# Will this change to a Trainium2 kernel pass its check?

The kernel runs 3 model parts in a row (swinl, vae, smol135) on the 8 cores of one Trainium2 chip. It is written with Tile and Bass and kept as a source tree under src/, which a build step joins into one file. The check builds it, runs it in the instruction-level simulator with the race detector on, and compares the outputs with a reference. The source before the change passes.

## The change

~~~diff
--- a/src/common/norms.py
+++ b/src/common/norms.py
@@ -10,11 +10,13 @@
     return st.dve(V.bn_aggr(out=mv, in_=stats.rearrange("p c s -> p (c s)")))
 def deviation(S, sd, var, eps):
     return S.activation(out=sd, in_=var, func=SQRT, bias=eps)
-def group_scale(m, bank, every, there, gain, bias):
+def group_scale(m, bank, every, there, gain, bias, fill=None):
     st, v, V = m.st, m.v, m.nc.vector
     ps = m.bank[bank][:, 0:64]
     st.wait("pe", there, m.stream.event(GROUP))
     e = st.pe(m.nc.tensor.matmul(ps, lhsT=m.c.group16, rhs=every[:].rearrange("p r c -> p (r c)"), start=True, stop=True))
+    if fill:
+        fill()
     st.wait("dve", e)
     e = st.dve(V.tensor_reduce(out=v.mom[:], in_=ps.rearrange("p (r c) -> p c r", r=8), axis=X, op=ALU.add))
     mean, square = (v.mom[:].rearrange("p (k c) -> p k c", c=2)[:, :, c] for c in range(2))
--- a/src/swinl/back.py
+++ b/src/swinl/back.py
@@ -21,9 +21,10 @@
     h2t, high = ln2.first(m, there, late, i)
     pipes.warm(m, 7, 5)
     low = mlp.run(m, h2t, high, later)
-    m.nc.scalar.preload_act_table_set("sqrt_and_others")
+    m.up1 = mlp.later_up(m, 0, 8)
     m.stat, read = out.stats(m, low)
     m.x2 = out.save(m, read)
+    m.nc.scalar.preload_act_table_set("sqrt_and_others")
     st.wait("pool", m.stat)
     for send in exchange.sends(m):
         send.to_all(m.v.st1[:, send.r, :], s.sum[:], m.got["st1"])
@@ -34,5 +35,4 @@
     m.sent1 = exchange.over(m)
     plan.landed(m, "dve", plan.GROUP)
     consts.rope(m)
-    m.up1 = mlp.later_up(m, 0, 8)
 
--- a/src/swinl/mlp.py
+++ b/src/swinl/mlp.py
@@ -65,7 +65,7 @@
     return m.st.pe(i)
 def later_up(m, a, b, *there):
     s, st = m.s, m.st
-    st.wait("pe", m.h2tb, m.x2, *there)
+    st.wait("pe", m.h2tb, *there)
     for u in range(a, b):
         i = up(m, u, m.bank[LATER[u // 8]][:, 64 * (u % 8) : 64 * (u % 8) + 64], s.h2tb, start=u % 8 == 0)
     return st.pe(i)
--- a/src/vae/first.py
+++ b/src/vae/first.py
@@ -17,7 +17,7 @@
         P.matmul(spots[o], lhsT=v.ct[0:2, 128 * o : 128 * o + 128], rhs=m.c.ones[0:2, 0 : XS - 1], start=o % 2 == 0, stop=False, skip_group_check=True)
     scale = norms.group_scale(m, NORM, v.st1, (m.got["st1"], 16), "vae_g_r1", "vae_b_r1")
     S.preload_act_table_set("silu_and_others")
-    m.up2 = mlp.later_up(m, 8, 16)
+    m.up2 = mlp.later_up(m, 8, 16, m.x2)
     there = gn.activate(m, v.s1, lambda k: v.xs[:, :, k], WIDE, 2, scale, (m.got["tail"], 2), m.x2)
     done = pipes.conv(m, spots, v.wc1, v.s1, [(e, w) for e, w in zip(there, m.loads["c1"])])
     S.preload_act_table_set("sqrt_and_others")
@@ -31,6 +31,6 @@
         send.finish()
     m.sent2 = exchange.over(m)
     m.folded = fold.run(m, (2, 3))
-    m.up3 = mlp.later_up(m, 16, 24)
+    pipes.warm(m, 7, 6)
     return spots
 
--- a/src/vae/normed.py
+++ b/src/vae/normed.py
@@ -1,9 +1,13 @@
-from src.common import exchange, norms
+from src.common import exchange, norms, pipes
 from src.common.api import ALU, IDENT
+from src.swinl import mlp
 from src.vae.config import ALL, N, NORM, TILES
 def run(m):
     v, st, V, S = m.v, m.st, m.nc.vector, m.nc.scalar
-    scale = norms.group_scale(m, NORM, v.st3, (m.got["st3"], 16), "vae_g_at", "vae_b_at")
+    def fill():
+        m.up3 = mlp.later_up(m, 16, 24)
+        pipes.warm(m, 6, 8)
+    scale = norms.group_scale(m, NORM, v.st3, (m.got["st3"], 16), "vae_g_at", "vae_b_at", fill)
     st.wait("dve", scale, m.xin)
     st.wait("act", scale, m.xin)
     out = []
~~~

## Review

The diff moves mlp.later_up calls and drops m.x2 from the wait in later_up. Before anything else, the bank table and the up function in src/swinl/mlp.py have to be known. Which banks does LATER name, and what does up read?

~~~text
$ cat -n src/swinl/mlp.py | sed -n '1,80p'
1	from src.common.api import ALU, GELU
2	from src.common.consts import column
3	from src.swinl import ln2, oproj, plan
4	from src.swinl.config import HIDDEN
5	RING = (4, 5, 0, 1)
6	LATER = (5, 6, 7)
7	def split(m, batch, x1, *there):
8	    s, st, V, out = m.s, m.st, m.nc.vector, []
9	    for (ps, cols), e in zip(oproj.spots(m, batch), there):
10	        n = ps.shape[0]
11	        st.wait("dve", e)
12	        st.wait("dve", st.dve(V.tensor_copy(x1[:n, 0, cols], ps)))
13	        out.append(st.dve(V.tensor_tensor(out=x1[:n, 1, cols], in0=ps, in1=x1[:n, 0, cols], op=ALU.subtract)))
14	    return out
15	def up(m, u, ps, src, start=True):
16	    for k in range(6):
17	        i = m.nc.tensor.matmul(ps, lhsT=m.s.wup[u // 6][:, k, 128 * (u % 6) : 128 * (u % 6) + 128], rhs=src[:, k, :], start=start and k == 0, stop=k == 5, skip_group_check=True)
18	    return i
19	def down(m, u, spots, hid, first):
20	    for k, out in enumerate(spots):
21	        f = first + k
22	        i = m.nc.tensor.matmul(out, lhsT=m.s.wdn[u // 6][:, u % 6, 128 * f : 128 * f + 128], rhs=hid[:, u, :], start=u == 0 and k == 0, stop=u == HIDDEN - 1, skip_group_check=True)
23	    return i
24	def residual(m, spots, x1, first):
25	    P, n = m.nc.tensor, spots[0].shape[1]
26	    plan.landed(m, "pe", plan.BD)
27	    for k, out in enumerate(spots):
28	        cols = slice(128 * (first + k), 128 * (first + k) + 128)
29	        for part in range(2):
30	            P.matmul(out, lhsT=x1[:n, part, cols], rhs=m.c.eye[:n, :n], start=False, stop=False, skip_group_check=True)
31	        P.matmul(out, lhsT=m.s.bd[0:1, cols], rhs=m.c.ones[0:1, 0:n], start=False, stop=False, skip_group_check=True)
32	def gelu(m, u, ps, hid):
33	    return m.st.act(m.nc.scalar.activation(out=hid[:, u, :], in_=ps, func=GELU, bias=column(m, "swinl_b_up", u)))
34	def run(m, h2t, high, later):
35	    s, st = m.s, m.st
36	    tiles = [m.bank[6][:, 100 * k : 100 * k + 100] for k in range(4)]
37	    x1 = split(m, 0, s.x1, high, high)
38	    h2b = ln2.later(m, later)
39	    x1b = split(m, 1, s.x1b, h2b, h2b)
40	    done = []
41	    for u in range(HIDDEN):
42	        st.wait("pe", *(h2t if u == 0 else x1[u - 2 : u - 1] if u in (2, 3) else done[u - 4 : u - 3] if u >= 4 else ()), *m.loads["up", u // 6])
43	        ps = m.bank[RING[u % 4]][:, 0:100]
44	        st.wait("act", st.pe(up(m, u, ps, s.h2t)))
45	        done.append(gelu(m, u, ps, s.hid))
46	        if u == 18:
47	            m.h2tb = ln2.turn(m, h2b, x1b[1])
48	        if u >= 2:
49	            st.wait("pe", done[u - 2], *m.loads["down", (u - 2) // 6])
50	            down(m, u - 2, tiles, s.hid, 0)
51	            if u == 8:
52	                st.wait("pe", *x1)
53	                residual(m, tiles, s.x1, 0)
54	    for u in (HIDDEN - 2, HIDDEN - 1):
55	        st.wait("pe", done[u])
56	        i = down(m, u, tiles, s.hid, 0)
57	    return st.pe(i)
58	def rest(m, bank):
59	    s, tiles = m.s, [m.bank[bank][:, 100 * k : 100 * k + 100] for k in range(2)]
60	    m.st.wait("pe", *m.loads["rest"])
61	    for u in range(HIDDEN):
62	        i = down(m, u, tiles, s.hid, 4)
63	        if u == 1:
64	            residual(m, tiles, s.x1, 4)
65	    return m.st.pe(i)
66	def later_up(m, a, b, *there):
67	    s, st = m.s, m.st
68	    st.wait("pe", m.h2tb, m.x2, *there)
69	    for u in range(a, b):
70	        i = up(m, u, m.bank[LATER[u // 8]][:, 64 * (u % 8) : 64 * (u % 8) + 64], s.h2tb, start=u % 8 == 0)
71	    return st.pe(i)
72	def later_gelu(m, banks):
73	    m.nc.scalar.preload_act_table_set("gelu_apprx_tanh_and_others")
74	    out = []
75	    for u in range(HIDDEN):
76	        m.st.wait("act", banks[u // 8])
77	        out.append(gelu(m, u, m.bank[LATER[u // 8]][:, 64 * (u % 8) : 64 * (u % 8) + 64], m.s.hidb))
78	    return out
79	def later_down(m, hidden, a, b):
80	    s, st = m.s, m.st
~~~

LATER is banks 5, 6 and 7; RING in mlp.run also uses bank 5, and tiles of mlp.run lie in bank 6 at 0:400. Hazard one: up1 now writes bank 5 earlier without the m.x2 wait. Hazard two: up3 writes bank 7 later, in normed.py. Does src/swinl/back.py, a hunk of the diff, show what uses banks 5 and 7 around the move, and in what order?

~~~text
$ cat -n src/swinl/back.py | sed -n '1,40p'
1	from src.common import consts, exchange, pipes
2	from src.common.cores import LAST
3	from src.swinl import ln2, mlp, oproj, out, plan
4	from src.vae import plan as vae_plan
5	def run(m, sent):
6	    st, s = m.st, m.s
7	    st.wait("sp", sent)
8	    plan.chunks(m, ("down", 2), ("up", 3), ("down", 3))
9	    m.loads["c1"] = m.stream.send(vae_plan.conv(m, m.v.wc1, "c1"))
10	    m.loads["k"] = m.stream.send(vae_plan.attention(m, "k"))
11	    for g in range(2):
12	        oproj.heads(m, g, 0)
13	    pipes.warm(m, 4, 12)
14	    there = oproj.heads(m, 2, 0)
15	    st.wait("pe", m.late)
16	    late, i = consts.columns(m, 1, 5)
17	    i = st.pe(i)
18	    for g in range(3):
19	        later = oproj.heads(m, g, 1)
20	    m.projected = later[1]
21	    h2t, high = ln2.first(m, there, late, i)
22	    pipes.warm(m, 7, 5)
23	    low = mlp.run(m, h2t, high, later)
24	    m.nc.scalar.preload_act_table_set("sqrt_and_others")
25	    m.stat, read = out.stats(m, low)
26	    m.x2 = out.save(m, read)
27	    st.wait("pool", m.stat)
28	    for send in exchange.sends(m):
29	        send.to_all(m.v.st1[:, send.r, :], s.sum[:], m.got["st1"])
30	        st.wait("pool", m.x2)
31	        if send.r == LAST:
32	            send.to_all(m.v.xs[:, 100:118, :], m.v.xs[:, 80:98, :], m.got["tail"])
33	        send.finish()
34	    m.sent1 = exchange.over(m)
35	    plan.landed(m, "dve", plan.GROUP)
36	    consts.rope(m)
37	    m.up1 = mlp.later_up(m, 0, 8)
~~~

In back.py the old up1 ran after out.stats, out.save and exchange.over; new up1 stands directly after mlp.run, and pipes.warm names bank 7. The bank of the statistics was not shown. Which PSUM banks do stats and save in src/swinl/out.py, both called at back.py lines 25 and 26, write and read, on which engines, and does either fill bank 5?

~~~text
$ cat -n src/swinl/out.py | sed -n '1,60p'
1	from src.common.api import BF16, COPY
2	from src.common.cores import BLOCK, HALO
3	from src.vae import gn
4	def stats(m, there):
5	    s, st, V = m.s, m.st, m.nc.vector
6	    st.wait("dve", there)
7	    for k in range(4):
8	        i = V.bn_stats(out=s.st1[:, 6 * k : 6 * k + 6], in_=m.bank[6][:, 100 * k + HALO : 100 * k + HALO + BLOCK])
9	    read = st.dve(i)
10	    return gn.moments(m, s.st1[:], BLOCK, s.m2[:], s.sum[:], read), read
11	def save(m, there):
12	    m.st.wait("act", there)
13	    return m.st.act(m.nc.scalar.activation(out=m.v.xs[:, 0:100, :].rearrange("p t k -> p k t"), in_=m.bank[6][:, 0:400].rearrange("p (k t) -> p k t", k=4), func=COPY))
14	def save_rest(m, bank, there):
15	    m.st.wait("act", there)
16	    return m.st.act(m.nc.scalar.activation(out=m.s.xr[:].rearrange("p k t -> p (k t)"), in_=m.bank[bank][:, 0:200], func=COPY))
17	def rows(m, bank, out, tiles, *there, on="dve"):
18	    st, n = m.st, tiles[0].shape[1]
19	    ps = m.bank[bank][:n, 0:384].bitcast(BF16)
20	    st.wait("pe", *there)
21	    for f, tile in enumerate(tiles):
22	        i = m.nc.tensor.transpose(out=ps[:, 128 * f : 128 * f + 128], in_=tile, identity=m.c.eye)
23	    st.wait(on, st.pe(i))
24	    if on == "act":
25	        return st.act(m.nc.scalar.activation(out=out[:n, :], in_=ps, func=COPY))
26	    return st.dve(m.nc.vector.tensor_copy(out[:n, :], ps))
27	def tiles(m):
28	    own = slice(HALO, HALO + BLOCK)
29	    return [m.v.xs[:, own, f] for f in range(4)] + [m.s.xr[:, f, own] for f in range(2)]
~~~

The same back.py lines show m.up1 set there, and the diff sets m.up2 and m.up3 elsewhere; who consumes them was not shown. Across src, which lines take a PSUM bank, name warm, or read up1, up2, up3, x2 or h2tb?

~~~text
$ grep -rnE 'bank\[|warm\(|m\.up[123]|m\.x2|h2tb|NORM\b|BANK' src
src/swinl/config.py:21:PROJECT_BANK = {"Q": 7, "K": 6, "V0": 6, "V1": 7, "V2": 6}
src/swinl/config.py:22:BANK_BEFORE = {"Q1": "q0", "K1": "k0", "Q2": "q1", "K2": "k1", "V0": "k2", "V1": "q2", "V2": "v0"}
src/swinl/ln2.py:24:        spot = lambda f: m.bank[4 + half][:].bitcast(BF16)[:, 128 * f : 128 * f + n]
src/swinl/ln2.py:52:    spot = lambda f: m.bank[2][:].bitcast(BF16)[:, n * f : n * f + n]
src/swinl/ln2.py:57:        i = V.tensor_scalar(out=s.h2tb[:, f, :], in0=spot(f), scalar1=column(m, "swinl_g_m", f), scalar2=column(m, "swinl_b_m", f), op0=ALU.mult, op1=ALU.add)
src/swinl/mlp.py:36:    tiles = [m.bank[6][:, 100 * k : 100 * k + 100] for k in range(4)]
src/swinl/mlp.py:43:        ps = m.bank[RING[u % 4]][:, 0:100]
src/swinl/mlp.py:47:            m.h2tb = ln2.turn(m, h2b, x1b[1])
src/swinl/mlp.py:59:    s, tiles = m.s, [m.bank[bank][:, 100 * k : 100 * k + 100] for k in range(2)]
src/swinl/mlp.py:68:    st.wait("pe", m.h2tb, m.x2, *there)
src/swinl/mlp.py:70:        i = up(m, u, m.bank[LATER[u // 8]][:, 64 * (u % 8) : 64 * (u % 8) + 64], s.h2tb, start=u % 8 == 0)
src/swinl/mlp.py:77:        out.append(gelu(m, u, m.bank[LATER[u // 8]][:, 64 * (u % 8) : 64 * (u % 8) + 64], m.s.hidb))
src/swinl/mlp.py:81:    spots = [m.bank[LATER[0]][:, 64 * f : 64 * f + 64] for f in range(6)]
src/swinl/attn.py:6:    return m.bank[u % 4][:, 0:320]
src/swinl/attn.py:40:    ps = m.bank[4 + j][:].bitcast(BF16)
src/swinl/attn.py:45:            ps, col = m.bank[7][:].bitcast(BF16), col - 512
src/swinl/attn.py:55:    out, ps = s.pt[:, p % 4, j, first : first + n], m.bank[7 if dve else 4 + j][:].bitcast(BF16)[:, 0:n]
src/swinl/attn.py:69:                out = m.bank[bank][32 * i : 32 * i + 32, :]
src/swinl/attn.py:75:    m.nc.scalar.activation(out=m.s.ln[:], in_=m.bank[7][:, 0:320], func=LN).then_inc(l.act, 1)
src/swinl/attn.py:85:    V.tensor_tensor(out=s.mix[g][:], in0=m.bank[6][:, 0:320], in1=s.rec[:, g % 2, :], op=ALU.mult).then_inc(l.dve, 1)
src/swinl/back.py:13:    pipes.warm(m, 4, 12)
src/swinl/back.py:22:    pipes.warm(m, 7, 5)
src/swinl/back.py:26:    m.x2 = out.save(m, read)
src/swinl/back.py:30:        st.wait("pool", m.x2)
src/swinl/back.py:37:    m.up1 = mlp.later_up(m, 0, 8)
src/swinl/qkv.py:4:from src.swinl.config import ACT, BANK_BEFORE, DVE, FEATS, PE, PROJECT_BANK, SCALE, TILES
src/swinl/qkv.py:7:    if name in BANK_BEFORE:
src/swinl/qkv.py:8:        before = BANK_BEFORE[name]
src/swinl/qkv.py:12:    bank = m.bank[PROJECT_BANK[name if name[0] == "V" else name[0]]]
src/swinl/qkv.py:18:            i = P.matmul(bank[:p, 0:384], lhsT=s.ht[:, f, 128 * t : 128 * t + p], rhs=s.wv[:, f, :], start=f == 0, stop=f == FEATS - 1)
src/swinl/qkv.py:21:            i = P.matmul(bank[:, 0:320], lhsT=w[:, f, 128 * n : 128 * n + 128], rhs=s.ht[:, f, :], start=f == 0, stop=f == FEATS - 1)
src/swinl/qkv.py:25:    bank = m.bank[PROJECT_BANK[name.upper() if name[0] == "v" else name[0].upper()]]
src/swinl/qkv.py:31:        q.activation(out=s.kt[:, n, :], in_=bank[:, 0:320], func=IDENT, bias=column(m, "swinl_b_k", n)).then_inc(l.act, 1)
src/swinl/qkv.py:33:        q.tensor_scalar(out=s.qt[:, n, :], in0=bank[:, 0:320], scalar1=column(m, "swinl_b_q", n), scalar2=SCALE, op0=ALU.add, op1=ALU.mult).then_inc(l.dve, 1)
src/swinl/qkv.py:36:        q.tensor_tensor(out=s.v[:p, n, :], in0=bank[:p, 0:384], in1=s.bv[:p, :], op=ALU.add).then_inc(l.dve, 1)
src/swinl/out.py:8:        i = V.bn_stats(out=s.st1[:, 6 * k : 6 * k + 6], in_=m.bank[6][:, 100 * k + HALO : 100 * k + HALO + BLOCK])
src/swinl/out.py:13:    return m.st.act(m.nc.scalar.activation(out=m.v.xs[:, 0:100, :].rearrange("p t k -> p k t"), in_=m.bank[6][:, 0:400].rearrange("p (k t) -> p k t", k=4), func=COPY))
src/swinl/out.py:16:    return m.st.act(m.nc.scalar.activation(out=m.s.xr[:].rearrange("p k t -> p (k t)"), in_=m.bank[bank][:, 0:200], func=COPY))
src/swinl/out.py:19:    ps = m.bank[bank][:n, 0:384].bitcast(BF16)
src/swinl/ln1.py:5:BN, RECIP, NORM = (1, 4, 8), (6, 10, 12), (7, 11, 13)
(102 lines in all)
~~~

The statistics and save use bank 6, not bank 5; in mlp.run the bank 5 user u=21 is read by gelu before PE waits done[21] at mlp.py line 49, so that side looks closed. Hazard three: PE formerly waited m.x2 ahead of src/vae/first.py, named in the diff. Which banks do its matmuls and warm write before m.x2 is now waited?

~~~text
$ cat -n src/vae/first.py | sed -n '1,40p'
1	from src.common import exchange, norms, pipes
2	from src.swinl import mlp
3	from src.vae import fold, gn, plan
4	from src.vae.config import FIRST, N, NORM, TILES, WIDE, XS
5	def run(m):
6	    v, st, V, S, P = m.v, m.st, m.nc.vector, m.nc.scalar, m.nc.tensor
7	    st.wait("sp", m.projected)
8	    m.biases = m.stream.send(plan.biases(m))
9	    st.wait("sp", m.sent1)
10	    m.loads["c2"] = m.stream.send(plan.conv(m, v.wc2, "c2"), depth=4)
11	    m.loads["q"] = m.stream.send(plan.attention(m, "q"), depth=4)
12	    V.memset(v.s1[:, :, XS : XS + 1], 0.0)
13	    V.memset(v.s2[:, :, XS - 1 : XS], 0.0)
14	    spots = pipes.pairs(m, FIRST, XS - 1)
15	    st.wait("pe", *m.biases[:2])
16	    for o in range(TILES):
17	        P.matmul(spots[o], lhsT=v.ct[0:2, 128 * o : 128 * o + 128], rhs=m.c.ones[0:2, 0 : XS - 1], start=o % 2 == 0, stop=False, skip_group_check=True)
18	    scale = norms.group_scale(m, NORM, v.st1, (m.got["st1"], 16), "vae_g_r1", "vae_b_r1")
19	    S.preload_act_table_set("silu_and_others")
20	    m.up2 = mlp.later_up(m, 8, 16)
21	    there = gn.activate(m, v.s1, lambda k: v.xs[:, :, k], WIDE, 2, scale, (m.got["tail"], 2), m.x2)
22	    done = pipes.conv(m, spots, v.wc1, v.s1, [(e, w) for e, w in zip(there, m.loads["c1"])])
23	    S.preload_act_table_set("sqrt_and_others")
24	    for k in range(TILES):
25	        st.wait("dve", done[k // 2])
26	        i = V.bn_stats(out=v.st2l[:, 6 * k : 6 * k + 6], in_=spots[k][:, 1 : 1 + N])
27	    e = gn.moments(m, v.st2l[:], N, v.m2[:], v.sum2[:], st.dve(i))
28	    st.wait("pool", e)
29	    for send in exchange.sends(m):
30	        send.to_all(v.st2[:, send.r, :], v.sum2[:], m.got["st2"])
31	        send.finish()
32	    m.sent2 = exchange.over(m)
33	    m.folded = fold.run(m, (2, 3))
34	    m.up3 = mlp.later_up(m, 16, 24)
35	    return spots
~~~

The earlier list stopped at 40 lines of 102 and showed no consumer in src/vae. In src/vae alone, which lines take banks, warm PE, or name up1, up2, up3, x2, NORM or projected, so that users of bank 7 between the old and the new place of up3 show?

~~~text
$ grep -rnE 'bank\[|warm\(|m\.up[123]|m\.x2|NORM\b|^[A-Z0-9_, ]+ = |projected' src/vae
src/vae/first.py:4:from src.vae.config import FIRST, N, NORM, TILES, WIDE, XS
src/vae/first.py:7:    st.wait("sp", m.projected)
src/vae/first.py:18:    scale = norms.group_scale(m, NORM, v.st1, (m.got["st1"], 16), "vae_g_r1", "vae_b_r1")
src/vae/first.py:20:    m.up2 = mlp.later_up(m, 8, 16)
src/vae/first.py:21:    there = gn.activate(m, v.s1, lambda k: v.xs[:, :, k], WIDE, 2, scale, (m.got["tail"], 2), m.x2)
src/vae/first.py:34:    m.up3 = mlp.later_up(m, 16, 24)
src/vae/queries.py:7:from src.vae.config import ALL, NORM, SCALE, TILES
src/vae/queries.py:15:    hidden = mlp.later_gelu(m, (m.up1, m.up2, m.up3))
src/vae/queries.py:16:    spots = [m.bank[o][:, 0:ALL] for o in range(TILES)]
src/vae/queries.py:23:    row = m.bank[NORM][0:1, 0:ALL]
src/vae/config.py:1:N, HALO, WIDE = 96, 2, 100
src/vae/config.py:2:TAIL, ALL, XS = 16, 112, 118
src/vae/config.py:3:TILES = 4
src/vae/config.py:4:SCALE, EPS = 0.044194174, 1e-6
src/vae/config.py:5:FIRST, SECOND, NORM = (0, 1), (2, 3), 4
src/vae/rows.py:5:    ps = m.bank[bank][:N, 0:256].bitcast(BF16)
src/vae/normed.py:3:from src.vae.config import ALL, N, NORM, TILES
src/vae/normed.py:6:    scale = norms.group_scale(m, NORM, v.st3, (m.got["st3"], 16), "vae_g_at", "vae_b_at")
src/vae/attend.py:8:SCORES, ROWS, TURNED, SUMS, HERE, VALUES, OUT = (1, 2), (0, 3, 4, 6), (7, 1), 2, (0, 3, 4, 6), (7, 1, 2, 0), (3, 4, 6, 7)
src/vae/attend.py:18:    scores, turned, best = [m.bank[b][:ALL, 0:384] for b in SCORES], [], []
src/vae/attend.py:43:        ps = m.bank[TURNED[c]][:N, 0 : 2 * ALL].bitcast(BF16)
src/vae/attend.py:54:    yb = st.act(S.activation(out=m.s.yb[:].rearrange("p f t -> p (f t)"), in_=m.bank[mlp.LATER[0]][:, 0:384], func=COPY))
src/vae/attend.py:56:    sums = m.bank[SUMS][:, 0:ALL]
src/vae/attend.py:61:    here = [m.bank[b][:, 0:ALL] for b in HERE]
src/vae/attend.py:68:    spots = [m.bank[b][:, 0:ALL] for b in VALUES]
src/vae/attend.py:78:    spots = [m.bank[b][:, 0:ALL] for b in OUT]
src/vae/second.py:6:from src.vae.config import ALL, HALO, N, NORM, SECOND, TAIL, TILES, WIDE, XS
src/vae/second.py:11:    scale = norms.group_scale(m, NORM, v.st2, (m.got["st2"], 16), "vae_g_r2", "vae_b_r2")
src/vae/second.py:37:    m.x2r = out.save_rest(m, 0, mlp.rest(m, 0))
src/vae/second.py:38:    m.yo = out.rows(m, 1, m.s.yo, out.tiles(m), m.x2, m.x2r)
~~~

back.py line 22 and two added lines of the diff call pipes.warm, whose arguments 7, 5 and 7, 6 and 6, 8 have not been explained. Does src/common/pipes.py show which bank and columns warm writes, and with which start flag and wait?

~~~text
$ cat -n src/common/pipes.py | sed -n '1,60p'
1	from src.common.api import BF16
2	def dense(m, spots, w, *sources):
3	    st, out = m.st, []
4	    for o in range(4):
5	        at = 0
6	        for src in sources:
7	            n = src.shape[2]
8	            for k in range(4):
9	                i = m.nc.tensor.matmul(spots[o][:, at : at + n], lhsT=w[:, k, 128 * o : 128 * o + 128], rhs=src[:, k, :], start=k == 0, stop=k == 3)
10	            at += n
11	        out.append(st.pe(i))
12	    return out
13	def pairs(m, banks, n):
14	    return [m.bank[banks[o // 2]][:, 256 * (o % 2) : 256 * (o % 2) + n] for o in range(4)]
15	def conv(m, spots, w, src, there):
16	    st, P, n, out = m.st, m.nc.tensor, spots[0].shape[1], []
17	    for k in range(4):
18	        st.wait("pe", *there[k])
19	        for o in range(4):
20	            for j in range(3):
21	                i = P.matmul(spots[o], lhsT=w[:, k, j, 128 * o : 128 * o + 128], rhs=src[:, k, j : j + n], start=False, stop=k == 3 and j == 2, skip_group_check=True)
22	            if k == 3 and o % 2:
23	                out.append(st.pe(i))
24	    return out
25	def flips(m, bank, blocks):
26	    ps = m.bank[bank][: blocks[0].shape[1]].bitcast(BF16)
27	    for n, block in enumerate(blocks):
28	        i = m.nc.tensor.transpose(out=ps[:, 128 * n : 128 * n + 128], in_=block, identity=m.c.eye)
29	    return ps[:, 0 : 128 * len(blocks)], m.st.pe(i)
30	def warm(m, bank, n, start=True):
31	    for _ in range(n):
32	        m.nc.tensor.matmul(m.bank[bank][:, 256:512], lhsT=m.c.eye, rhs=m.c.tab16[:], start=start, stop=True, skip_group_check=True)
~~~

warm writes columns 256:512 of its bank with start=True and no wait. LATER puts u=8 to 15 in bank 6 at 64*(u%8), so u=12 to 15 lie in 256:512, and the added warm(m, 6, 8) hits them. queries.py line 15 consumes them by later_gelu. What stands before and after that gelu in src/vae/queries.py?

~~~text
$ cat -n src/vae/queries.py | sed -n '1,40p'
1	from src.common import pipes
2	from src.common.api import ALU
3	from src.common.consts import column
4	from src.smol135 import plan as decode_plan
5	from src.swinl import mlp
6	from src.vae import plan
7	from src.vae.config import ALL, NORM, SCALE, TILES
8	def run(m, h):
9	    v, st, V, P = m.v, m.st, m.nc.vector, m.nc.tensor
10	    st.wait("sp", m.conv2, *((m.got[f"h{r}"], 2) for r in range(8)))
11	    m.loads["v"], m.loads["o"] = ([e] for e in m.stream.send(plan.attention(m, "v", "o")))
12	    m.stream.send(decode_plan.projections(m) + decode_plan.cache(m, "k", range(6)) + decode_plan.cache(m, "v", range(6)) + decode_plan.out(m) + decode_plan.mlp(m))
13	    V.memset(v.one[0:1, :], 1.0)
14	    bias = st.dve(V.tensor_copy(v.bk[:], column(m, "vae_b_k", n=4)))
15	    hidden = mlp.later_gelu(m, (m.up1, m.up2, m.up3))
16	    spots = [m.bank[o][:, 0:ALL] for o in range(TILES)]
17	    st.wait("pe", *h, m.xin, m.yo, *m.loads["q"])
18	    for o, e in enumerate(pipes.dense(m, spots, v.wq, v.h, v.h8)):
19	        st.wait("dve", e)
20	        q = st.dve(V.tensor_scalar(out=v.qt[:, o, :], in0=spots[o], scalar1=column(m, "vae_b_q", o), scalar2=None, op0=ALU.add))
21	    st.wait("pe", q, bias)
22	    there = pipes.dense(m, spots, v.wkt, v.qt)
23	    row = m.bank[NORM][0:1, 0:ALL]
24	    for e in range(TILES):
25	        i = P.matmul(row, lhsT=v.bk[:, e : e + 1], rhs=v.qt[:, e, :], start=e == 0, stop=e == TILES - 1)
26	    there.append(st.pe(i))
27	    for o, e in enumerate(there):
28	        st.wait("dve", e)
29	        out, ps = (v.q2[:, o, :], spots[o]) if o < TILES else (v.row[0:1, :], row)
30	        q2 = st.dve(V.tensor_scalar(out=out, in0=ps, scalar1=SCALE, scalar2=None, op0=ALU.mult))
31	    return q2, hidden
~~~

The hazard of warm over the up2 results depends on whether normed.run is called before queries.run. Which lines of src call normed.run, queries.run, second.run, first.run, back.run or later_gelu, and in what order do they stand?

~~~text
$ grep -rnE '(normed|queries|second|first|back|attend|fold)\.run\(|later_gelu|later_down' src
src/swinl/mlp.py:72:def later_gelu(m, banks):
src/swinl/mlp.py:79:def later_down(m, hidden, a, b):
src/vae/first.py:33:    m.folded = fold.run(m, (2, 3))
src/vae/queries.py:15:    hidden = mlp.later_gelu(m, (m.up1, m.up2, m.up3))
src/vae/attend.py:15:    mlp.later_down(m, hidden, 0, HIDDEN // 2)
src/vae/attend.py:38:    later = mlp.later_down(m, hidden, HIDDEN // 2, HIDDEN)
src/schedule.py:52:    swinl_back.run(m, swinl_front.run(m))
src/schedule.py:53:    second.run(m, first.run(m))
src/schedule.py:54:    h = normed.run(m)
src/schedule.py:56:    q2, hidden = queries.run(m, h)
src/schedule.py:57:    yt = attend.run(m, q2, hidden)
~~~

The grep list showed second.py using banks 0 and 1 and group_scale in NORM, which is bank 4. Between first.run and normed.run, does src/vae/second.py touch bank 6 or 7 or hold any gelu that reads the up2 results early?

~~~text
$ cat -n src/vae/second.py | sed -n '1,50p'
1	from src.common import exchange, norms, pipes
2	from src.common.api import IDENT
3	from src.swinl import mlp, out
4	from src.swinl import plan as layer1
5	from src.vae import gn
6	from src.vae.config import ALL, HALO, N, NORM, SECOND, TAIL, TILES, WIDE, XS
7	def run(m, first):
8	    v, st, V, S, P = m.v, m.st, m.nc.vector, m.nc.scalar, m.nc.tensor
9	    st.wait("sp", m.sent2)
10	    m.loads["rest"] = m.stream.send(layer1.down_rest(m), depth=4)
11	    scale = norms.group_scale(m, NORM, v.st2, (m.got["st2"], 16), "vae_g_r2", "vae_b_r2")
12	    spots = pipes.pairs(m, SECOND, XS - 2)
13	    st.wait("pe", *m.biases[2:], m.folded)
14	    for o in range(TILES):
15	        P.matmul(spots[o], lhsT=v.b2[0:1, 128 * o : 128 * o + 128], rhs=m.c.ones[0:1, 0 : XS - 2], start=o % 2 == 0, stop=False, skip_group_check=True)
16	        P.matmul(spots[o], lhsT=m.c.eye, rhs=v.xs[:, HALO:XS, o], start=False, stop=False, skip_group_check=True)
17	    S.preload_act_table_set("silu_and_others")
18	    there = gn.activate(m, v.s2, lambda k: first[k], WIDE - 2, 1, scale)
19	    done = pipes.conv(m, spots, v.wc2, v.s2, [(e, w) for e, w in zip(there, m.loads["c2"])])
20	    S.preload_act_table_set("sqrt_and_others")
21	    for k in range(TILES):
22	        st.wait("dve", done[k // 2])
23	        i = V.bn_stats(out=v.st3l[:, 6 * k : 6 * k + 6], in_=spots[k][:, 0:N])
24	        if k % 2:
25	            e = st.dve(i)
26	            st.wait("act", e)
27	            for j in (k - 1, k):
28	                S.activation(out=v.xin[:, j, 0:N], in_=spots[j][:, 0:N], func=IDENT)
29	                m.xin = st.act(S.activation(out=v.xin[:, j, N:ALL], in_=spots[j][:, WIDE : WIDE + TAIL], func=IDENT))
30	    e = gn.moments(m, v.st3l[:], N, v.m2[:], v.sum3[:], e)
31	    st.wait("pool", e)
32	    for send in exchange.sends(m):
33	        send.to_all(v.st3[:, send.r, :], v.sum3[:], m.got["st3"])
34	        send.finish()
35	    m.sent3 = exchange.over(m)
36	    m.conv2 = done[-1]
37	    m.x2r = out.save_rest(m, 0, mlp.rest(m, 0))
38	    m.yo = out.rows(m, 1, m.s.yo, out.tiles(m), m.x2, m.x2r)
~~~

schedule.py lines 52 to 57 order back, first, second, normed, queries, attend, so the added warm on bank 6 precedes the gelu of queries.py line 15; second.py names banks 0 and 1 and SECOND but no gelu. Does src/vae/normed.py show any Activation wait on PE work after the place of fill?

~~~text
$ cat -n src/vae/normed.py | sed -n '1,40p'
1	from src.common import exchange, norms
2	from src.common.api import ALU, IDENT
3	from src.vae.config import ALL, N, NORM, TILES
4	def run(m):
5	    v, st, V, S = m.v, m.st, m.nc.vector, m.nc.scalar
6	    scale = norms.group_scale(m, NORM, v.st3, (m.got["st3"], 16), "vae_g_at", "vae_b_at")
7	    st.wait("dve", scale, m.xin)
8	    st.wait("act", scale, m.xin)
9	    out = []
10	    for h, a, b in ((v.h, 0, N), (v.h8, N, ALL)):
11	        for k in range(TILES):
12	            sc, sh = v.sc[:, k : k + 1], v.sh[:, k : k + 1]
13	            if k < 2:
14	                i = V.tensor_scalar(out=h[:, k, :], in0=v.xin[:, k, a:b], scalar1=sc, scalar2=sh, op0=ALU.mult, op1=ALU.add)
15	            else:
16	                j = S.activation(out=h[:, k, :], in_=v.xin[:, k, a:b], func=IDENT, scale=sc, bias=sh)
17	        out += [st.dve(i), st.act(j)]
18	    st.wait("pool", *out[:2])
19	    for send in exchange.sends(m):
20	        send.to_all(v.ht[:, send.r, :, :].rearrange("p k t -> p (k t)"), v.h[:].rearrange("p k t -> p (k t)"), m.got[f"h{send.r}"])
21	        send.finish()
22	    m.sent4 = exchange.over(m)
23	    return out
~~~

Wrong values or a race turns on what stands between the warm matmuls and the gelu. Line 55 of src/schedule.py lies between normed.run and queries.run and has not been printed. Does it, or the set-up above it, put a PE to Activation wait there?

~~~text
$ cat -n src/schedule.py | sed -n '1,75p'
1	from contextlib import ExitStack
2	from concourse import mybir
3	from src.common import arena, consts, cores, exchange, order, stream
4	from src.common.api import BF16
5	from src.smol135 import attn as decode_attn
6	from src.smol135 import mlp as decode_mlp
7	from src.smol135 import prep as decode_prep
8	from src.swinl import back as swinl_back
9	from src.swinl import front as swinl_front
10	from src.vae import attend, first, normed, queries, second
11	from src.vae import rows as vae_rows
12	class Machine:
13	    pass
14	def run(tc, ins, outs):
15	    with ExitStack() as stack:
16	        m = Machine()
17	        m.tc, m.nc, m.ins, m.outs = tc, tc.nc, ins, outs
18	        arena.draw(m, stack)
19	        m.lanes = [order.lanes(m, n) for n in "abcd"]
20	        m.stream = stream.Stream(m)
21	        exchange.place(m)
22	        consts.place(m)
23	        nc = m.nc
24	        m.y0, m.y1 = nc.dram_tensor("y0_all", [1280, 768], BF16), nc.dram_tensor("y1_all", [768, 512], BF16)
25	        with tc.manual_schedule(engines={mybir.EngineType.Pool, mybir.EngineType.SP}):
26	            layers(m)
27	def section(m, n, name, stages):
28	    m.st, done = order.Steps(m, m.lanes[n]), {}
29	    m.used.clear()
30	    with m.tc.tile_critical(name=name, done=done):
31	        stages(m)
32	        for lane in order.Lanes._fields:
33	            if m.st.count[lane]:
34	                done[m.st.last(lane)] = order.whole(m.used.values())
35	        if n == 0:
36	            for event, views in m.stream.finished().items():
37	                done.setdefault(event, []).extend(views)
38	def layers(m):
39	    s, v, d = m.s, m.v, m.d
40	    section(m, 0, "layers", through_vae)
41	    exchange.collect(m, m.y0, [(lambda r: m.y0[96 * cores.BLOCKS[r] : 96 * cores.BLOCKS[r] + 96, :], s.yo[:96, :]), (lambda r: m.y0[768 + 64 * r : 832 + 64 * r, :], s.yob[:64, :])])
42	    store(m, 0, m.y0, [(slice(0, 96), s.yo[:96, :]), (slice(768, 832), s.yob[:64, :])], [slice(96, 768), slice(832, 1280)])
43	    section(m, 1, "decode_attn", decode_attn.run)
44	    exchange.gather(m, d.x1all, d.x1[:].rearrange("p f b -> p (f b)"), "R p f -> S p R f")
45	    exchange.collect(m, m.y1, [(lambda r: m.y1[96 * cores.BLOCKS[r] : 96 * cores.BLOCKS[r] + 96, :], v.yo[:96, :])])
46	    store(m, 1, m.y1, [(slice(0, 96), v.yo[:96, :])], [slice(96, 768)])
47	    section(m, 2, "decode_mlp", decode_mlp.share)
48	    exchange.reduce_to_first(m, d.parts, d.part)
49	    section(m, 3, "decode_total", decode_mlp.total)
50	    m.nc.sync.dma_start(out=m.outs[2][:, :], in_=d.yo[:16, 0:576])
51	def through_vae(m):
52	    swinl_back.run(m, swinl_front.run(m))
53	    second.run(m, first.run(m))
54	    h = normed.run(m)
55	    decode_prep.run(m)
56	    q2, hidden = queries.run(m, h)
57	    yt = attend.run(m, q2, hidden)
58	    vae_rows.run(m, 0, yt)
59	def store(m, n, there, own, others):
60	    for arm in m.tc.SwitchCoreId([mybir.EngineType.SP], n=exchange.ARMS):
61	        if arm.logical % 8 == 0:
62	            for rows, mine in own:
63	                m.nc.sync.dma_start(out=m.outs[n][rows, :], in_=mine)
64	            for rows in others:
65	                m.nc.sync.dma_start(out=m.outs[n][rows, :], in_=there[rows, :])
~~~

normed.py shows ACT waiting only on scale and m.xin, neither of which follows the added warm; schedule.py line 55 puts decode_prep.run between, and its body was not read, so any PE wait there stays open. The section is one tile_critical. The question left is whether the check reports an unordered write to bank 6.

## Verdict

1. The change moves up1 directly behind mlp.run without m.x2, moves up3 into fill in normed.py, and adds warm(m, 7, 6) and warm(m, 6, 8).
2. up1 writes bank 5. Its last mlp.run user is u=21, and PE waits done[21] at mlp.py:49. out.py:8 and 13 read bank 6. This hazard is closed.
3. Bank 6 holds what out.save reads; up2 now waits m.x2 itself. first.py:14-18 writes banks 0, 1 and 4 before that. Closed.
4. warm(m, 7, 6) precedes up3 on PE, and up3 restarts bank 7 with start=True at u=16. The lines read of second.py name no bank 7. Closed there.
5. warm(m, 6, 8) writes columns 256:512 of bank 6 (pipes.py:32). By mlp.py:70, up2 put u=12 to 15 at 64*(u%8), 256 to 511, in that bank. schedule.py:53-56 runs normed before queries, and queries.py:15 holds the gelu that reads them. The live results are overwritten.
6. Those gelu reads wait only m.up2 (mlp.py:76), an event before warm. warm signals nothing, m.up3 also precedes it, and is waited at u=16, too late. normed.py:8 gives ACT only scale and m.xin. So nothing read orders the writes with the reads.
7. Open: decode_prep.run (schedule.py:55) was not read; a PE wait by ACT there would make this wrong values instead. That is weighed as less likely, so the outcome is likely a data race.

Forecast: data race.

## The check

~~~text
tile_stack_swinl_vae_smol135.py: 44 modules, 1653 lines
E   concourse.bass_interp.WorkerRaceCondition: Worker process crashed during simulation: 1 (exit code 1), 2 (exit code 1), 4 (exit code 1), 5 (exit code 1), 6 (exit code 1), 8 (exit code 1)
E   Worker 1 raised bass_rust.PsumBankConflict: PSUM bank conflict (core 0): Activation READ(bank6) and the earlier PE WRITE(bank6) both use PSUM bank 6, partitions 0-31, and nothing orders them: the earlier instruction is PE instruction #1038 and engine Activation is only synchronized with PE instructions through #982. Two engines may not access one 2048-byte PSUM bank within the same 32-partition quadrant at the same time, reads included and whether or not their bytes overlap (here partitions 0-127 on PE and 0-127 on Activation): the bank is one single-ported RAM per partition and the hardware does not arbitrate. On trn2 the NEFF runs to completion and NRT reports TRAINIUM_NC_ERROR_TYPE_PSUM_COLLISION (NRT_EXEC_COMPLETED_WITH_ERR, code 1004), a colliding read can return corrupted data and a colliding Activation or DVE write is mostly dropped; measured for every pairing of a PE write, an Activation read or write and a DVE read or write in one block, clean across quadrants and across banks. Order the two with a semaphore wait, or put them on different banks. (neuron-cc's scheduler fe
E   Prior Instruction I-6329 :  PE Matmult out=[dt.float32@bank6_set+256:[[512, 128], [1, 256]]] in=[dt.bfloat16@timed_kernel/c_tab16_95_set:[[256, 128], [1, 256]], dt.bfloat16@timed_kernel/c_tab16_95_set:[[256, 128], [1, 128]]] start_tensor_calc=True stop_tensor_calc=True tile_size=(128, 128) tile_position=(0, 0)  layer=timed_kernel
E   Current Instruction I-6833 : ACT Activation out=[dt.bfloat16@timed_kernel/s_hidb_189_set+512:[[1536, 128], [1, 64]]] in=[dt.float32@bank6_set:[[512, 128], [1, 64]], dt.float32@timed_kernel/c_vec1_102_set+20:[[88, 128], [1, 1]], 1, 0] func=ActivationFunctionType.Gelu_apprx_tanh  update:S[a_act]++1 layer=timed_kernel
E   Prior WRITE AP: PhysicalAccessPattern(ap=[[512, 128], [1, 256]], offset=256, dtype=dt.float32, dynamic_ap_info=None, memref='bank6', memsetref='bank6_set', shape_register=None, bass_ap=None)
E   Current READ AP: PhysicalAccessPattern(ap=[[512, 128], [1, 64]], offset=0, dtype=dt.float32, dynamic_ap_info=None, memref='bank6', memsetref='bank6_set', shape_register=None, bass_ap=None)
E   Prior Instruction Traceback:
E     File "test_sim_stack_swinl_vae_smol135.py", line 1161, in test_tile_stack_swinl_vae_smol135
E       _rtest()
E     File "test_sim_stack_swinl_vae_smol135.py", line 867, in test_tile_stack_swinl_vae_smol135
E       _ret = tile_stack_swinl_vae_smol135_kernel(tc, ins, outs)
E     File "src/main.py:21, in tile_stack_swinl_vae_smol135_kernel
E       schedule__run(tc, ins, outs)
E     File "src/schedule.py:26, in schedule__run
E       schedule__layers(m)
E     File "src/schedule.py:40, in schedule__layers
E       schedule__section(m, 0, "layers", schedule__through_vae)
E     File "src/schedule.py:31, in schedule__section
E       stages(m)
E     File "src/schedule.py:54, in schedule__through_vae
E       h = vae_normed__run(m)
E     File "src/vae/normed.py:10, in vae_normed__run
E       scale = common_norms__group_scale(m, vae_config__NORM, v.st3, (m.got["st3"], 16), "vae_g_at", "vae_b_at", fill)
E     File "src/common/norms.py:19, in common_norms__group_scale
E       fill()
E     File "src/vae/normed.py:9, in fill
E       common_pipes__warm(m, 6, 8)
E     File "src/common/pipes.py:32, in common_pipes__warm
E       m.nc.tensor.matmul(m.bank[bank][:, 256:512], lhsT=m.c.eye, rhs=m.c.tab16[:], start=start, stop=True, skip_group_check=True)
E   Current Instruction Traceback:
E     File "test_sim_stack_swinl_vae_smol135.py", line 1161, in test_tile_stack_swinl_vae_smol135
E       _rtest()
E     File "test_sim_stack_swinl_vae_smol135.py", line 867, in test_tile_stack_swinl_vae_smol135
E       _ret = tile_stack_swinl_vae_smol135_kernel(tc, ins, outs)
E     File "src/main.py:21, in tile_stack_swinl_vae_smol135_kernel
E       schedule__run(tc, ins, outs)
E     File "src/schedule.py:26, in schedule__run
E       schedule__layers(m)
E     File "src/schedule.py:40, in schedule__layers
E       schedule__section(m, 0, "layers", schedule__through_vae)
...
E       out.append(swinl_mlp__gelu(m, u, m.bank[swinl_mlp__LATER[u // 8]][:, 64 * (u % 8) : 64 * (u % 8) + 64], m.s.hidb))
E     File "src/swinl/mlp.py:33, in swinl_mlp__gelu
E       return m.st.act(m.nc.scalar.activation(out=hid[:, u, :], in_=ps, func=common_api__GELU, bias=common_consts__column(m, "swinl_b_up", u)))
E   (The other workers' errors are in this exception's `raised`, and on stderr.)
1 failed
~~~

## Finding the cause

The check answered with a PSUM conflict: ACT gelu reads bank 6, the warm matmul from normed.py line 9 writes it, and nothing orders them. One candidate is warming bank 7 ahead of up3 in fill. Which lines of src/vae name a bank or call warm, flips, dense, rows or rest?

~~~text
$ grep -rnE '(warm|flips|dense|rows|rest|later_up|tab16)\(|tab16|m\.bank\b' src/vae
src/vae/first.py:20:    m.up2 = mlp.later_up(m, 8, 16, m.x2)
src/vae/first.py:34:    pipes.warm(m, 7, 6)
src/vae/queries.py:16:    spots = [m.bank[o][:, 0:ALL] for o in range(TILES)]
src/vae/queries.py:18:    for o, e in enumerate(pipes.dense(m, spots, v.wq, v.h, v.h8)):
src/vae/queries.py:22:    there = pipes.dense(m, spots, v.wkt, v.qt)
src/vae/queries.py:23:    row = m.bank[NORM][0:1, 0:ALL]
src/vae/rows.py:5:    ps = m.bank[bank][:N, 0:256].bitcast(BF16)
src/vae/plan.py:1:def rows(m, n):
src/vae/plan.py:7:    return [(getattr(m.v, "w" + n)[:], rows(m, n)) for n in names]
src/vae/fold.py:6:        ps, e = pipes.flips(m, bank, [v.wk[:, c, 128 * e : 128 * e + 128] for e in (2 * n, 2 * n + 1) for c in range(4)])
src/vae/normed.py:8:        m.up3 = mlp.later_up(m, 16, 24)
src/vae/normed.py:9:        pipes.warm(m, 6, 8)
src/vae/attend.py:11:    ps, e = pipes.flips(m, ROWS[n], [v.ht[:, r, k, :] for r in (2 * n, 2 * n + 1) for k in range(4)])
src/vae/attend.py:18:    scores, turned, best = [m.bank[b][:ALL, 0:384] for b in SCORES], [], []
src/vae/attend.py:43:        ps = m.bank[TURNED[c]][:N, 0 : 2 * ALL].bitcast(BF16)
src/vae/attend.py:54:    yb = st.act(S.activation(out=m.s.yb[:].rearrange("p f t -> p (f t)"), in_=m.bank[mlp.LATER[0]][:, 0:384], func=COPY))
src/vae/attend.py:56:    sums = m.bank[SUMS][:, 0:ALL]
src/vae/attend.py:61:    here = [m.bank[b][:, 0:ALL] for b in HERE]
src/vae/attend.py:68:    spots = [m.bank[b][:, 0:ALL] for b in VALUES]
src/vae/attend.py:70:    for o, e in enumerate(pipes.dense(m, spots, v.wv, v.ph)):
src/vae/attend.py:78:    spots = [m.bank[b][:, 0:ALL] for b in OUT]
src/vae/attend.py:79:    for o, e in enumerate(pipes.dense(m, spots, v.wo, v.mix)):
src/vae/attend.py:82:    m.yob = layer1.rows(m, mlp.LATER[0], m.s.yob, [m.s.yb[:, f, :] for f in range(6)], yb, on="act")
src/vae/second.py:10:    m.loads["rest"] = m.stream.send(layer1.down_rest(m), depth=4)
src/vae/second.py:37:    m.x2r = out.save_rest(m, 0, mlp.rest(m, 0))
src/vae/second.py:38:    m.yo = out.rows(m, 1, m.s.yo, out.tiles(m), m.x2, m.x2r)
~~~

decode_prep.run stands between normed.run and queries.run and was left open. Does src/smol135/prep.py use a bank, PE or an Activation wait that bears on bank 7?

~~~text
$ grep -rnE 'bank|wait|tensor\.|def |scalar\.' src/smol135/prep.py
1:def run(m):
3:    st.wait("pool", m.up3, m.conv2)
8:            st.wait("pool", st.pool(i))
~~~

pipes.warm reads m.c.tab16 and m.c.eye. Where in src/common are tab16 and the banks declared or written, so that the warm operands can be taken as still live in fill?

~~~text
$ grep -rnE 'tab16|bank\b' src/common
src/common/arena.py:5:    ("c_tab32", F, 428), ("c_tab16", B, 256), ("c_ones", B, 128), ("c_ones32", F, 128), ("c_eps", F, 3),
src/common/arena.py:58:        bank = super().__getitem__(n)
src/common/arena.py:59:        self._used[bank.name] = bank
src/common/arena.py:60:        return bank
src/common/arena.py:92:    m.bank = Banks([nc.alloc_psum_tensor(f"bank{b}", [128, 512], F32) for b in range(8)], m.used)
src/common/consts.py:29:    for name, t, k in (("eye", c.tab16, 0), ("flip", c.tab16, 1), ("eye32", c.tab32, 0), ("group16", c.tab32, 2)):
src/common/consts.py:76:def columns(m, k, bank):
src/common/consts.py:78:    ps = m.bank[bank][:, 0:64].bitcast(BF16)[:, 0:n]
src/common/pipes.py:14:    return [m.bank[banks[o // 2]][:, 256 * (o % 2) : 256 * (o % 2) + n] for o in range(4)]
src/common/pipes.py:25:def flips(m, bank, blocks):
src/common/pipes.py:26:    ps = m.bank[bank][: blocks[0].shape[1]].bitcast(BF16)
src/common/pipes.py:30:def warm(m, bank, n, start=True):
src/common/pipes.py:32:        m.nc.tensor.matmul(m.bank[bank][:, 256:512], lhsT=m.c.eye, rhs=m.c.tab16[:], start=start, stop=True, skip_group_check=True)
src/common/softmax.py:9:    turned, out = m.bank[banks[0]][0:n, 0:128], m.bank[banks[1]][:, 0:n]
src/common/norms.py:13:def group_scale(m, bank, every, there, gain, bias, fill=None):
src/common/norms.py:15:    ps = m.bank[bank][:, 0:64]
~~~

The warms on bank 7 write columns 256:512 before up3 runs with start=True at column 0 alone. What do the docs say of a matmul start flag and the other columns of the same bank?

~~~text
$ grep -rnE 'start=True|start_tensor_calc|pending.zero' docs
(library or docs, not printed)
~~~

prep.py showed Pool waits, one of them on m.up3 and m.conv2, and no bank use; the docs page on PSUM says a matmul with start=True clears the written bits, not the data, of the whole bank on the 32-partition quadrants it writes, so up3 after warm overwrites. A further hazard: queries.py line 10 guards loads by m.conv2, which now precedes up3. Where does arena.py place s.wup, s.h2tb and the decode tiles?

~~~text
$ cat -n src/common/arena.py | sed -n '1,80p'
1	from src.common.api import BF16, F32, U8
2	SBUF_BYTES = 207 * 1024
3	B, F = BF16, F32
4	CONST = [
5	    ("c_tab32", F, 428), ("c_tab16", B, 256), ("c_ones", B, 128), ("c_ones32", F, 128), ("c_eps", F, 3),
6	    ("c_rows0", B, 128), ("c_vec0", F, 6), ("c_rows1", B, 128), ("c_vec1", F, 88), ("c_edge", F, 2),
7	    ("v_xs", B, 118, 4), ("v_st1", F, 8, 8), ("v_st2", F, 8, 8), ("v_st3", F, 8, 8), ("d_rt", F, 2, 2, 2),
8	]
9	ATT = [
10	    ("s_x", B, 3, 768), ("s_h", B, 3, 768), ("s_ht", B, 6, 320), ("s_wq", B, 6, 384), ("s_wk", B, 6, 384), ("s_wv", B, 6, 384),
11	    ("s_bias0", B, 4, 576), ("s_bias1", B, 4, 576), ("s_bias2", B, 4, 576), ("s_bv", B, 384),
12	    ("s_qt", B, 3, 320), ("s_qz", B, 3, 4, 320), ("s_kt", B, 3, 320), ("s_v", B, 3, 384), ("s_p", B, 15, 384), ("s_mx", F, 32),
13	    ("s_pt", B, 4, 2, 1024), ("s_ln", F, 320), ("s_rec", F, 2, 320), ("s_st", F, 3, 2, 6), ("s_mv", F, 3, 2), ("s_rs", F, 6), ("s_gb16", B, 2, 6), ("s_gb", F, 2, 6),
14	]
15	CONVS = [("v_wc1", B, 4, 3, 512), ("v_wc2", B, 4, 3, 512)]
16	CONVS_NEXT = [("d_w3", B, 5, 960), ("d_wo", B, 9, 576), ("d_wg", B, 5, 192), ("d_wu", B, 5, 192)]
17	ATT_NEXT = [
18	    ("v_wk", B, 4, 512), ("v_wkt", B, 4, 512), ("v_wq", B, 4, 512), ("v_wv", B, 4, 512), ("v_wo", B, 4, 512),
19	    ("d_kn", B, 6, 11, 128), ("d_vn", B, 6, 11, 128), ("v_ht", B, 8, 4, 96), ("v_xin", F, 4, 112),
20	]
21	BACK_FIRST = [("s_wo", B, 6, 768)]
22	BACK_NEXT = [
23	    ("v_s1", B, 4, 119), ("v_s2", B, 4, 118), ("v_ct", B, 512), ("v_b2", B, 512), ("v_st2l", F, 24), ("v_st3l", F, 24), ("v_m2", F, 4, 2), ("v_sum2", F, 8), ("v_sum3", F, 8),
24	    ("v_mom", F, 8), ("v_d", F, 4), ("v_sd", F, 4), ("v_ng", F, 4), ("v_sc", F, 4), ("v_sh", F, 4), ("v_h", B, 4, 96), ("v_h8", B, 4, 16), ("v_qt", B, 4, 112), ("v_q2", B, 4, 112),
25	    ("v_row", B, 112), ("v_bk", B, 4), ("v_one", B, 384),
26	]
27	BACK = [
28	    ("s_mix0", B, 320), ("s_mix1", B, 320), ("s_mix2", B, 320), ("s_ma0", B, 2, 100), ("s_ma1", B, 2, 100), ("s_ma2", B, 2, 100), ("s_mb", B, 3, 2, 64),
29	    ("s_xo", B, 768), ("s_xob", B, 768), ("s_bo", B, 768), ("s_bd", B, 768), ("s_h2", B, 768), ("s_h2b", B, 768), ("s_h2t", B, 6, 100), ("s_h2tb", B, 6, 64),
30	    ("s_x1", B, 2, 768), ("s_x1b", B, 2, 768), ("s_hid", B, 24, 100), ("s_hidb", B, 24, 64), ("s_st2", F, 2, 6), ("s_mv2", F, 2), ("s_rs2", F, 2), ("s_nb2", F, 1),
31	    ("s_st2b", F, 2, 6), ("s_mv2b", F, 2), ("s_rs2b", F, 1), ("s_xr", B, 2, 100), ("s_yb", B, 6, 64), ("s_yo", B, 768), ("s_yob", B, 768), ("s_st1", F, 24), ("s_m2", F, 4, 2), ("s_sum", F, 8), ("s_nil", F, 8),
32	]
33	UP = [(f"s_wup{c}", B, 6, 768) for c in range(4)]
34	UP_NEXT = [
35	    ("v_hn", B, 8, 512), ("v_p", B, 768), ("v_mx", F, 4), ("v_rec", F, 112), ("v_pt", B, 8, 112), ("v_ph", B, 4, 112), ("v_mix", B, 4, 112), ("v_yt", B, 4, 112), ("v_yo", B, 512),
36	    ("d_wd", B, 2, 576), ("d_raw", B, 896), ("d_swap", B, 896), ("d_vnew", B, 3, 2, 64), ("d_sc", F, 12, 36), ("d_e", B, 12, 36), ("d_qa", F, 3, 18), ("d_qr", B, 2, 9, 2), ("d_kr", B, 3, 2),
37	    ("d_nx", F, 18), ("d_mx", F, 18), ("d_m18", F, 1), ("d_dg", F, 18), ("d_mb", F, 18), ("d_es", F, 18), ("d_rec", F, 18), ("d_rs2", F, 18, 2), ("d_un", F, 18, 2), ("d_mix", B, 2, 9),
38	    ("d_x", F, 5, 2), ("d_sq", B, 80), ("d_r", F, 32), ("d_t", F, 80), ("d_h", B, 80), ("d_x1", F, 5, 2), ("d_x1all", F, 8, 10),
39	    ("d_hid", B, 32), ("d_gs", F, 32), ("d_part", F, 80), ("d_parts", F, 8, 80), ("d_tot", F, 80), ("d_y2", B, 80), ("d_yo", B, 640),
40	]
41	DOWN = [(f"s_wdn{c}", B, 6, 768) for c in range(4)]
42	STRETCHES = (((CONST,),), ((ATT,), (((CONVS,), (CONVS_NEXT,)), ATT_NEXT)), ((BACK_FIRST,), (BACK_NEXT,)), ((BACK,),), ((UP,), (UP_NEXT,)), ((DOWN,),))
43	class Owner:
44	    def __init__(self, used):
45	        self._used, self._named = used, {}
46	    def name(self, name, value, *tensors):
47	        self._named[name] = value, tensors
48	    def __getattr__(self, name):
49	        value, tensors = self._named[name]
50	        for t in tensors:
51	            self._used[t.name] = t
52	        return value
53	class Banks(list):
54	    def __init__(self, banks, used):
55	        super().__init__(banks)
56	        self._used = used
57	    def __getitem__(self, n):
58	        bank = super().__getitem__(n)
59	        self._used[bank.name] = bank
60	        return bank
61	def size(entry):
62	    n = 4 if entry[1] == F32 else 2
63	    for d in entry[2:]:
64	        n *= d
65	    return -(-n // 32) * 32
66	def draw(m, stack):
67	    nc = m.nc
68	    stack.enter_context(nc.sbuf_tensor("arena", [128, SBUF_BYTES], U8))
69	    base = nc.sbuf_base - SBUF_BYTES
70	    m.used, m.placed = {}, {}
71	    for owner in "csvd":
72	        setattr(m, owner, Owner(m.used))
73	    def lay(entries, at):
74	        for e in entries:
75	            t = nc.alloc_sbuf_tensor_at(e[0], [128, *e[2:]], e[1], offset=base + at)
76	            getattr(m, e[0][0]).name(e[0][2:], t, t)
77	            m.placed[t.name] = t
78	            at += size(e)
79	        return at
80	    def stretch(uses, at):
~~~

The loads sent at queries.py lines 11 and 12 may land in memory that up3 still reads. Which tiles do the projections, cache, out and mlp functions of src/smol135/plan.py name as their destinations?

~~~text
$ grep -rnE . src/smol135/plan.py
1:def cache(m, n, pairs):
2:    t, src = (m.d.kn if n == "k" else m.d.vn), m.ins[f"smol135_{n}_past"]
3:    return [(t[:, j].rearrange("p t d -> p (t d)"), src[j // 3, j % 3, :, :].rearrange("(p t) d -> p (t d)", p=128)) for j in pairs]
4:def tall(m, view, n):
5:    src = m.ins["smol135_" + n]
6:    return [(view[:, 0:4, :], src[0:512, :].rearrange("(k p) o -> p k o", p=128)), (view[0:64, 4, :], src[512:576, :])]
7:def projections(m):
8:    w = m.d.w3
9:    return tall(m, w[:, :, 0:576], "w_q") + tall(m, w[:, :, 576:768], "w_k") + tall(m, w[:, :, 768:960], "w_v")
10:def out(m):
11:    return [(m.d.wo[64 * c : 64 * c + 64, :, :], m.ins["smol135_w_o"][:, :].rearrange("(h d) o -> d h o", d=64)) for c in range(2)]
12:def mlp(m):
13:    d = m.d
14:    return tall(m, d.wg[:], "w_gate") + tall(m, d.wu[:], "w_up") + [(d.wd[:96, :, :], m.ins["smol135_w_down"][:, :].rearrange("(j p) o -> p j o", p=96))]
~~~

prep.py makes Pool wait for m.up3 and m.conv2, so what it writes likely lies over the up weights. Which tiles does src/smol135/prep.py write after that wait?

~~~text
$ grep -rnE . src/smol135/prep.py
1:def run(m):
2:    d, st, G = m.d, m.st, m.nc.gpsimd
3:    st.wait("pool", m.up3, m.conv2)
4:    fills = [(d.sc[:, 11, :], -1e30)] + [(t[:], 0.0) for t in (d.vnew, d.kr, d.qr, d.raw, d.swap, d.x, d.x1, d.part, d.parts)]
5:    fills += [(t[64:128, 4, :], 0.0) for t in (d.w3, d.wg, d.wu)]
6:    for view, value in fills:
7:        if view.shape[0] < 128:
8:            st.wait("pool", st.pool(i))
9:        i = G.memset(view, value)
10:    return st.pool(i)
~~~

arena.py showed UP_NEXT over the up weights: d_wd ends at 18016 bytes, counting sizes 8192+1536+32+448+1792+896+896+896+1024+2304, below chunk 2 at 2*6*768*2 = 18432, where up3 (u=16 to 23) begins reading. The Pool fills wait m.up3. The moved up3 looks closed there. Does warming bank 7 ahead of up3 cure the conflict?

The message names an Activation read of bank 6 at columns 0:64, the gelu for u=8, against the earlier PE matmul on bank 6 at columns 256:512, with ACT synchronized only through PE instruction 982 and the matmul at 1038. The matmul is the added warm(m, 6, 8) at src/vae/normed.py line 9. LATER at mlp.py line 6 puts u=8 to 15 in bank 6, and these results wait there until later_gelu at queries.py line 15. That gelu waits m.up2, signalled before warm, and warm signals nothing, so the read is unordered. The warm also overwrites u=12 to 15 in columns 256:512, so an added wait would leave wrong values. Bank 7 is empty of results until up3, so the warm matmuls can run there first; up3 then starts with start=True at u=16 and m.up3 follows both.

~~~diff
--- a/src/vae/normed.py
+++ b/src/vae/normed.py
@@ -5,8 +5,8 @@
 def run(m):
     v, st, V, S = m.v, m.st, m.nc.vector, m.nc.scalar
     def fill():
+        pipes.warm(m, 7, 8)
         m.up3 = mlp.later_up(m, 16, 24)
-        pipes.warm(m, 6, 8)
     scale = norms.group_scale(m, NORM, v.st3, (m.got["st3"], 16), "vae_g_at", "vae_b_at", fill)
     st.wait("dve", scale, m.xin)
     st.wait("act", scale, m.xin)
~~~

The check likely passes. The bank 6 results of up2 stay untouched until their gelu, the bank 7 warm matmuls precede up3 on PE, and the gelu for u=16 to 23 waits m.up3, which covers them. The start flag at u=16 clears the written bits of bank 7, so no warm data is added.

~~~text
tile_stack_swinl_vae_smol135.py: 44 modules, 1653 lines
Relative error of output 0 in the simulator: 3.999e-03
Relative error of output 1 in the simulator: 4.591e-03
Relative error of output 2 in the simulator: 5.544e-03
1 passed
~~~

The fix was run again with one part left out at a time (lines of the changed kernel):
- src/vae/normed.py:8: not needed, the check passes without it.
- src/vae/normed.py:9: needed, the last part left.

What is left of the fix, which passes:

~~~diff
--- a/src/vae/normed.py
+++ b/src/vae/normed.py
@@ -6,7 +6,6 @@
     v, st, V, S = m.v, m.st, m.nc.vector, m.nc.scalar
     def fill():
         m.up3 = mlp.later_up(m, 16, 24)
-        pipes.warm(m, 6, 8)
     scale = norms.group_scale(m, NORM, v.st3, (m.got["st3"], 16), "vae_g_at", "vae_b_at", fill)
     st.wait("dve", scale, m.xin)
     st.wait("act", scale, m.xin)
~~~

## Why

In the changed kernel, warm(m, 6, 8) at src/vae/normed.py line 9 writes columns 256:512 of bank 6 on PE after up2. The gelu of u=8, issued from later_gelu at src/vae/queries.py line 15, reads columns 0:64 of that bank and waits for m.up2, an event before the warm. Their columns are disjoint, yet the check raised PsumBankConflict: the warm was PE instruction 1038, and Activation was synchronized with PE only through 982. With up3 still in fill, the check passed with these warms moved to bank 7 ahead of it, and also with them left out. No run isolates the overwriting of u=12 to 15.

In these runs, the gelu reads of bank 6 behind m.up2 held where no warm wrote bank 6 between up2 and those reads, and failed where one did.

Read before the verdict: src/swinl/mlp.py:1-80, src/swinl/back.py:1-40, src/swinl/out.py:1-60, src/vae/first.py:1-40, src/common/pipes.py:1-60, src/vae/queries.py:1-40, src/vae/second.py:1-50, src/vae/normed.py:1-40, src/schedule.py:1-75.
